# Will this change to a Trainium2 kernel pass its check?

The kernel runs 3 model parts in a row (whispd, granmoe, helium) on the 8 cores of one Trainium2 chip. It is written with Tile and Bass and kept as a source tree under src/, which a build step joins into one file. The check builds it, runs it in the instruction-level simulator with the race detector on, and compares the outputs with a reference. The source before the change passes.

## The change

~~~diff
--- a/src/common/exchange.py
+++ b/src/common/exchange.py
@@ -1,27 +1,33 @@
+from contextlib import contextmanager
 from concourse import bass, mybir
 from concourse.replica_groups import get_hbm_peer
 from src.common.dt import GROUP
-def broadcast(k, dst, src, stream=None, **pattern):
-    with k.tc.collective(replica_groups=GROUP, shared_outs=[dst], sems=1, stream=stream) as cc:
-        inc = cc.remote_dma_broadcast_einops(dst, src, remote_sem=cc.sems[0], **pattern)
-        cc.wait_inc(cc.sems[0], inc, acquire=[dst])
-def all_gather(k, dst, src, pattern, stream=None):
-    broadcast(k, dst, src, stream, repeat=pattern)
-def all_to_all(k, dst, src, pattern, stream=None):
-    broadcast(k, dst, src, stream, rearrange=pattern)
-def to_pair(k, stream, sends):
-    dsts = [dst for dst, _, _ in sends]
-    with k.tc.collective(replica_groups=GROUP, shared_outs=dsts, sems=1, stream=stream) as cc:
-        sem = cc.sems[0]
-        for arm in k.tc.SwitchCoreId([mybir.EngineType.Pool], n=128):
+class Exchange:
+    def __init__(self, cc, dsts):
+        self.cc, self.dsts = cc, dsts
+    def broadcast(self, src, hold=False, **pattern):
+        [dst] = self.dsts
+        inc = self.cc.remote_dma_broadcast_einops(dst, src, remote_sem=self.cc.sems[0], **pattern)
+        self.cc.wait_inc(self.cc.sems[0], inc, acquire=[dst], block_collective=hold)
+    def gather(self, src, pattern, hold=False):
+        self.broadcast(src, hold, repeat=pattern)
+    def scatter(self, src, pattern, hold=False):
+        self.broadcast(src, hold, rearrange=pattern)
+    def to_pair(self, tc, srcs, engines):
+        sem = self.cc.sems[0]
+        for arm in tc.SwitchCoreId([mybir.EngineType.Pool], n=128):
             peer = get_hbm_peer(arm.pa)
-            cc.remote_dma_fused([
+            self.cc.remote_dma_fused([
                 bass.RemoteDMATransfer(
-                    dma_engine_mask=engines & peer.peer_dma_mask,
+                    dma_engine_mask=mask & peer.peer_dma_mask,
                     srcs=[src],
                     dsts=[bass.Dst(dst, rid=peer.peer_routing_id, pnc=peer.peer_pid, write_sem=sem.sem)],
                 )
-                for dst, src, engines in sends
+                for dst, src, mask in zip(self.dsts, srcs, engines, strict=True)
             ])
-        cc.wait_inc(sem, sum(e.bit_count() for _, _, e in sends), acquire=dsts)
+        self.cc.wait_inc(sem, sum(e.bit_count() for e in engines), acquire=self.dsts)
+@contextmanager
+def opened(k, *dsts, stream=None):
+    with k.tc.collective(replica_groups=GROUP, shared_outs=list(dsts), sems=1, stream=stream) as cc:
+        yield Exchange(cc, list(dsts))
 
--- a/src/common/stream.py
+++ b/src/common/stream.py
@@ -5,10 +5,6 @@
     buf: str
     src: object
     part: object = slice(None)
-def pieces(buf, src, width=256):
-    for at in range(0, src.shape[2], width):
-        cols = slice(at, at + width)
-        yield Load(buf, src[:, :, cols], (slice(None), slice(None), cols))
 class Gate(NamedTuple):
     mark: str
 class Stream:
--- a/src/common/transpose.py
+++ b/src/common/transpose.py
@@ -1,5 +1,5 @@
-def blocks(k, out, x, which, rows):
-    x = x[:rows, :].rearrange("t (p c) -> t c p", p=128)
+def blocks(k, out, x, which, rows, major="p"):
+    x = x[:rows, :].rearrange("t (p c) -> t c p" if major == "p" else "t (c p) -> t c p", p=128)
     for i, c in enumerate(which):
         k.nc.tensor.transpose(out[:, i, :rows], x[:, c, :], k["ident"][:rows, :rows])
 
--- a/src/granmoe/loads.py
+++ b/src/granmoe/loads.py
@@ -1,4 +1,4 @@
-from src.common.stream import Gate, Load, pieces
+from src.common.stream import Gate, Load
 def loads(k, parts):
     names = {"g": "gate", "u": "up", "d": "down"}
     for part in parts.split():
@@ -6,7 +6,7 @@
             yield Gate(part[1:-1])
             continue
         src = k.ins[f"granmoe_w_{names[part[0]]}"][int(part[1]), :, :].rearrange("(k p) f -> p k f", p=128)
-        yield from pieces("w" + part, src)
+        yield Load("w" + part, src)
 def gates(k):
     yield Load("gates", k.ins["granmoe_gates"][:, :])
 
--- a/src/granmoe/plan.py
+++ b/src/granmoe/plan.py
@@ -16,7 +16,7 @@
     *[Buf(f"ehT{i}", (128, FT, T), BF16, "g_exp", "g_exp") for i in range(2)],
     Buf("yb", (T, D), BF16, "g_exp", "g_mix"),
     Buf("y5", (128, DT, 24), BF16, "g_mix", "g_mix"),
-    Buf("rx5", (128, 8, DT * 24), BF16, "g_exp", "h_in"),
+    Buf("rx5", (128, 8, DT * 24), BF16, "w_sum", "h_in"),
     Buf("rx6", (128, D), BF16, "g_exp", "h_mix"),
     Buf("sel16", (T, ROWS), BF16, "w_in", "g_mix"),
     Buf("sum16", (128, ROWS), BF16, "w_in", "h_mix"),
--- a/src/granmoe/result.py
+++ b/src/granmoe/result.py
@@ -1,15 +1,10 @@
 from src.common.dt import ALU, F32
-from src.common.exchange import all_gather, all_to_all
 from src.granmoe.config import DT, MIX, ROWS
-def hand_over(k, tokens, bank):
-    n = 24
-    ps = k.banks.tile(bank, (128, DT, n), F32, "y5_ps")
+def tokens(k, which, bank):
+    ps = k.banks.tile(bank, (128, DT, 24), F32, "y5_ps")
     for c in range(DT):
-        k.nc.tensor.matmul(ps[:, c, :], k["yb"][:, c * 128:(c + 1) * 128], k["ident"][:, tokens], start=True, stop=True)
+        k.nc.tensor.matmul(ps[:, c, :], k["yb"][:, c * 128:(c + 1) * 128], k["ident"][:, which], start=True, stop=True)
     k.nc.vector.tensor_copy(k["y5"][:], ps[:])
-    all_gather(k, k["rx5"][:], k["y5"][:].rearrange("p c t -> p (c t)"), "R p n -> S p R n")
-def scatter(k):
-    all_to_all(k, k["rx6"][:], k["yb"][:], "R (S t) d -> S (R t) d", "side")
 def rows(k, bank):
     for n in range(2):
         cols = slice(n * 512, (n + 1) * 512)
@@ -18,7 +13,6 @@
         for lo, hi in ((0, 512),) if n == 0 else ((512, 768), (768, 1024)):
             x = k["x16"][:, lo % 768:lo % 768 + hi - lo]
             k.nc.vector.scalar_tensor_tensor(k["y16"][:, lo:hi], ps[:, lo - 512 * n:hi - 512 * n], MIX, x, ALU.mult, ALU.add)
-def gather(k):
-    all_gather(k, k["rx7"][:], k["y16"][:], "R t d -> S (R t) d", "side")
+def store(k):
     k.nc.sync.dma_start(out=k.outs[1][:, :], in_=k["rx7"][:])
 
--- a/src/helium/out.py
+++ b/src/helium/out.py
@@ -1,6 +1,5 @@
 from concourse import bass
 from src.common.dt import ALU, F32
-from src.common.exchange import all_gather
 from src.common.gemm import chain
 from src.helium.config import B, D, DT, E, G, OUT
 def run(k):
@@ -11,6 +10,6 @@
     first = k.ids.dve % 4 * OUT
     x = k["hxn"][:].rearrange("b c f -> b (c f)")[:, bass.ds(first, OUT)]
     nc.vector.tensor_tensor(k["hy"][:], y[:], x, ALU.add)
-    all_gather(k, k["rx9"][:], k["hy"][:], "R b c -> S b R c")
-    nc.sync.dma_start(out=k.outs[2][:, :], in_=k["rx9"][:].rearrange("b r c -> b (r c)"))
+def store(k):
+    k.nc.sync.dma_start(out=k.outs[2][:, :], in_=k["rx9"][:].rearrange("b r c -> b (r c)"))
 
--- a/src/schedule.py
+++ b/src/schedule.py
@@ -2,7 +2,8 @@
 from src.common import consts, ids, norms, stream, vectors, warm
 from src.common.background import Background
 from src.common.dt import ACT
-from src.common.exchange import all_gather
+from src.common.exchange import opened
+from src.common.stream import Gate
 from src.granmoe import config as gconfig, enter as genter, experts, loads as gloads, plan as gplan, result as gresult, select
 from src.helium import attn, config as hconfig, enter as henter, loads as hloads, out, past, plan as hplan, qkv as hqkv, rope
 from src.whispd import config as wconfig, cross_attn, enter, ffn, loads as wloads, masks, memory, out_proj, plan, qkv, result, self_attn
@@ -16,15 +17,20 @@
     return [*small, *plan.BUFS, *gplan.BUFS, *hplan.BUFS]
 def loads(k):
     yield from wloads.loads(k)
+    yield Gate("mix1")
     yield from hloads.past(k)
-    yield from hloads.weights(k, "kv")
+    yield Gate("keys")
     yield from wloads.second(k)
+    yield Gate("mix2")
     for group in hconfig.VECTORS:
         yield from vectors.loads(k, group)
     yield from gloads.gates(k)
     yield from hloads.trig(k)
-    yield from gloads.loads(k, "g0 u0 d0 g1 u1 d1 g2 u2 d2 g3 u3 d3")
-    yield from hloads.weights(k, "qo")
+    yield from gloads.loads(k, "g0 u0 d0")
+    yield from hloads.weights(k, "k")
+    yield Gate("low")
+    yield from gloads.loads(k, "g1 u1 d1 g2 u2 d2 g3 u3 d3")
+    yield from hloads.weights(k, "vqo")
 def setup(k):
     k.ids = ids.Ids(k.nc)
     k.vec = vectors.Vectors(k, GROUPS)
@@ -33,90 +39,112 @@
     k.nc.scalar.preload_act_table_set(norms.TABLES)
     consts.make(k)
     ids.load(k)
-    warm.run(k, 16, 7)
     k.vec.widen(wconfig.VECTORS[0])
 def late_setup(k):
     g = k.nc.gpsimd
     masks.run(k)
     qkv.set_ones(k, k["v1"])
     g.memset(k["pT1"][:, :, 96:], 0.0)
-    memory.twice(k)
     qkv.set_ones(k, k["cv0"])
     for m in ("mix1", "mix2"):
         g.memset(k[m][64:128, 1, :], 0.0)
+    memory.twice(k)
     enter.residual(k)
+def self_attention(k, bg):
+    with opened(k, k["rx1"][:]) as x:
+        late_setup(k)
+        k.stage("w_qkv")
+        qkv.run(k)
+        k.stage("w_self")
+        self_attn.run(k, bg)
+        k.stage("w_mix1")
+        x.gather(k["mix1"][:], "R p a t -> S p R a t")
+    with opened(k, *memory.key_parts(k, 1), stream="keys") as x:
+        bg.step(7)
+        x.to_pair(k.tc, memory.key_parts(k, 0), memory.ENGINES)
+    k.vec.widen(wconfig.VECTORS[2], 6)
+    k.nc.gpsimd.memset(k["pT2"][:, :, 96:], 0.0)
+def cross_attention(k, bg):
+    with opened(k, *memory.value_parts(k, 1), stream="values") as x:
+        def fill():
+            bg.drain()
+            x.to_pair(k.tc, memory.value_parts(k, 0), memory.ENGINES)
+        k.stage("w_out1")
+        out_proj.run(k, "mix1", "rx1", "woA", "woB", "xb1", "x_1", "h2", "h2T", "whispd_g_c", "whispd_b_c", fill)
+    with opened(k, k["rx2"][:]) as x:
+        k.stage("w_cq")
+        cross_attn.queries(k)
+        select.run(k)
+        k.stage("w_cross")
+        cross_attn.run(k)
+        k.stage("w_mix2")
+        x.gather(k["mix2"][:], "R p a t -> S p R a t")
+    past.zeros(k)
+    past.run(k, (4, 5), (0, 1))
+    warm.run(k, 6, 6)
+def feed_forward(k):
+    with opened(k, k["rx3"][:]) as x:
+        k.stage("w_out2")
+        out_proj.run(k, "mix2", "rx2", "wcoA", "wcoB", "xb2", "x_2", "h3", "h3T", "whispd_g_m", "whispd_b_m", lambda: past.run(k, (6,), (2,)))
+        k.nc.scalar.preload_act_table(ACT.Gelu_apprx_tanh)
+        k.stage("w_up")
+        ffn.up(k)
+        k.nc.scalar.preload_act_table_set(norms.TABLES)
+        k.stage("w_down")
+        ffn.down(k)
+        k.stage("w_sum")
+        x.gather(k["part"][:LOW, :], "R p d -> S p R d", hold=True)
+    with opened(k, k["rx3b"][:], stream="side") as x:
+        x.gather(k["part"][LOW:, :], "R p d -> S p R d")
+    k.vec.widen(hconfig.VECTORS[0], 2)
+    rope.make(k, 3)
+    warm.run(k, 12, 0)
 def whispd(k):
     bg = Background(memory.units(k))
     enter.run(k)
     k.vec.widen(wconfig.VECTORS[1], 4)
-    late_setup(k)
-    k.stage("w_qkv")
-    qkv.run(k)
-    k.stage("w_self")
-    self_attn.run(k, bg)
-    k.stage("w_mix1")
-    all_gather(k, k["rx1"][:], k["mix1"][:], "R p a t -> S p R a t")
-    bg.step(7)
-    memory.send_keys(k)
-    k.vec.widen(wconfig.VECTORS[2])
-    k.nc.gpsimd.memset(k["pT2"][:, :, 96:], 0.0)
-    select.run(k)
-    k.stage("w_out1")
-    def fill():
-        bg.drain()
-        memory.send_values(k)
-    out_proj.run(k, "mix1", "rx1", "woA", "woB", "xb1", "x_1", "h2", "h2T", "whispd_g_c", "whispd_b_c", fill)
-    k.stage("w_cq")
-    cross_attn.queries(k)
-    k.stage("w_cross")
-    cross_attn.run(k)
-    k.stage("w_mix2")
-    all_gather(k, k["rx2"][:], k["mix2"][:], "R p a t -> S p R a t")
-    past.zeros(k)
-    past.run(k, (4, 5), (0, 1))
-    k.stage("w_out2")
-    out_proj.run(k, "mix2", "rx2", "wcoA", "wcoB", "xb2", "x_2", "h3", "h3T", "whispd_g_m", "whispd_b_m", lambda: past.run(k, (6,), (2,)))
-    k.nc.scalar.preload_act_table(ACT.Gelu_apprx_tanh)
-    k.stage("w_up")
-    ffn.up(k)
-    k.nc.scalar.preload_act_table_set(norms.TABLES)
-    k.stage("w_down")
-    ffn.down(k)
-    k.stage("w_sum")
-    all_gather(k, k["rx3"][:], k["part"][:LOW, :], "R p d -> S p R d")
-    all_gather(k, k["rx3b"][:], k["part"][LOW:, :], "R p d -> S p R d", "side")
-    k.vec.widen(hconfig.VECTORS[0], 2)
-    rope.make(k, 3)
-    warm.run(k, 6, 0)
+    self_attention(k, bg)
+    cross_attention(k, bg)
+    feed_forward(k)
 def granmoe(k):
-    k.stage("g_in")
-    genter.run(k, (6, 7))
-    k.stage("g_exp")
-    experts.run(k, lambda: genter.token_norms(k, 4))
-    k.stage("g_mix")
-    gresult.hand_over(k, hconfig.ROWS, 0)
+    with opened(k, k["rx5"][:]) as x:
+        k.stage("g_in")
+        genter.run(k, (6, 7))
+        k.stage("g_exp")
+        experts.run(k, lambda: genter.token_norms(k, 4))
+        k.stage("g_mix")
+        gresult.tokens(k, hconfig.ROWS, 0)
+        x.gather(k["y5"][:].rearrange("p c t -> p (c t)"), "R p n -> S p R n", hold=True)
+    with opened(k, k["rx6"][:], stream="side") as x:
+        x.scatter(k["yb"][:], "R (S t) d -> S (R t) d")
     k.nc.scalar.preload_act_table_set(norms.TABLES)
     result.high(k, 1)
     result.rows(k, 2)
     genter.own_rows(k, 3)
-    gresult.scatter(k)
 def helium(k):
-    k.stage("h_in")
-    henter.run(k)
-    henter.token_norms(k)
-    k.stage("h_qkv")
-    hqkv.run(k)
-    gresult.rows(k, 6)
-    gresult.gather(k)
-    k.stage("h_attn")
-    attn.run(k)
-    k.stage("h_mix")
-    all_gather(k, k["rx8"][:], k["hmix"][:], "R p n -> S p R n")
+    with opened(k, k["rx7"][:], stream="side") as x:
+        k.stage("h_in")
+        henter.run(k)
+        henter.token_norms(k)
+        k.stage("h_qkv")
+        hqkv.run(k)
+        gresult.rows(k, 6)
+        x.gather(k["y16"][:], "R t d -> S (R t) d")
+    with opened(k, k["rx8"][:]) as x:
+        k.stage("h_attn")
+        attn.run(k)
+        k.stage("h_mix")
+        x.gather(k["hmix"][:], "R p n -> S p R n")
+    gresult.store(k)
     henter.natural(k)
-    k.stage("h_out")
-    out.run(k)
+    warm.run(k, 8, 1)
+    with opened(k, k["rx9"][:]) as x:
+        k.stage("h_out")
+        out.run(k)
+        x.gather(k["hy"][:], "R b c -> S b R c")
+    out.store(k)
 def run(k):
-    with k.tc.manual_schedule(engines={EngineType.PE, EngineType.Activation, EngineType.DVE}):
+    with k.tc.manual_schedule(engines={EngineType.PE, EngineType.Activation, EngineType.DVE, EngineType.Pool}):
         setup(k)
         whispd(k)
         granmoe(k)
--- a/src/whispd/config.py
+++ b/src/whispd/config.py
@@ -18,6 +18,6 @@
 VECTORS = [
     Group("vec_in", tuple(Vec(f"whispd_{n}", D) for n in ("g_a", "b_a"))),
     Group("vec_qk", tuple(Vec(f"whispd_b_{n}", COLS, "r") for n in ("q", "k", "ck", "cq"))),
-    Group("vec_w", tuple(Vec(f"whispd_{n}", D) for n in ("g_c", "b_c", "g_m", "b_m", "b_up"))),
+    Group("vec_w", tuple(Vec(f"whispd_{n}", D, "c") for n in ("g_c", "b_c", "g_m", "b_m", "b_up"))),
 ]
 
--- a/src/whispd/cross_attn.py
+++ b/src/whispd/cross_attn.py
@@ -22,7 +22,9 @@
         k = self.k
         s = k.banks.tile(2 * (self.scored % 2), (HALF, 2, 512), F32, "s2_ps")
         for n in range(2):
-            k.nc.tensor.matmul(s[:, n, :384], head(k, "cqA", "cqB", h), keys(k, h, j, n * 384, 384), start=True, stop=True)
+            mm = k.nc.tensor.matmul(s[:, n, :384], head(k, "cqA", "cqB", h), keys(k, h, j, n * 384, 384), start=True, stop=True)
+            if j:
+                k.marks.setdefault("keys", mm)
         k.nc.vector.reduce_max(self.part[:, self.scored:self.scored + 1], s[:, :, :384], axis=XY)
         self.scored += 1
         if j:
--- a/src/whispd/enter.py
+++ b/src/whispd/enter.py
@@ -3,12 +3,12 @@
 from src.common.consts import eps
 from src.common.dt import ACT, ALU, BF16, F32
 from src.whispd.config import HALF, LN_EPS
-def turn(k, h, hT, gain, bias, banks, rows):
+def turn(k, h, hT, gain, bias, banks, rows, major="p"):
     for j in range(2):
         which = range(3 * j, 3 * j + 3)
         t = k.banks.tile(banks[j], (128, 3, rows * len(h)), BF16, "hT_ps")
         for n, one in enumerate(h):
-            transpose.blocks(k, t[:, :, n * rows:(n + 1) * rows], one, which, rows)
+            transpose.blocks(k, t[:, :, n * rows:(n + 1) * rows], one, which, rows, major)
         for i, c in enumerate(which):
             g, b = k.vec.col(gain, c), k.vec.col(bias, c)
             if j:
--- a/src/whispd/ffn.py
+++ b/src/whispd/ffn.py
@@ -5,7 +5,7 @@
     nc = k.nc
     for m in range(KT):
         ps = k.banks.tile(m, (128, HALF), F32, "up_ps")
-        chain(k, ps[:], ((k["wup"][:, c, m::KT], k["h3T"][:, c, :]) for c in range(KT)))
+        chain(k, ps[:], ((k["wup"][:, c, m * 128:(m + 1) * 128], k["h3T"][:, c, :]) for c in range(KT)))
         nc.scalar.activation(k["hidT"][:, m, :], ps[:], ACT.Gelu_apprx_tanh, bias=k.vec.col("whispd_b_up", m))
     nc.gpsimd.tensor_tensor(k["xb3"][:], k["x_2"][:], k["bdown_row"][:], ALU.add)
     nc.gpsimd.tensor_scalar(k["xb3"][:], k["xb3"][:], 0.25, None, ALU.mult)
--- a/src/whispd/loads.py
+++ b/src/whispd/loads.py
@@ -1,5 +1,5 @@
 from src.common import vectors
-from src.common.stream import Load, pieces
+from src.common.stream import Load
 from src.whispd.config import COLS, HALF, KT, LOW, VECTORS
 def wide(w):
     return w[:, :].rearrange("(p c) n -> p c n", c=KT)
@@ -31,12 +31,12 @@
     for part, src in zip("AB", heads(w["o"])):
         yield Load(f"wo{part}", src)
     yield from vectors.loads(k, later)
-    yield Load("wcq", wide(w["cq"]))
+    yield Load("wcq", rows(w["cq"]))
 def second(k):
     yield row(k, "co", HALF)
     for part, src in zip("AB", heads(k.ins["whispd_w_co"])):
-        yield from pieces(f"wco{part}", src)
+        yield Load(f"wco{part}", src)
     yield row(k, "down", HALF)
-    yield from pieces("wup", wide(k.ins["whispd_w_up"]))
-    yield from pieces("wdown", wide(k.ins["whispd_w_down"]))
+    for n in ("up", "down"):
+        yield Load(f"w{n}", rows(k.ins[f"whispd_w_{n}"]))
 
--- a/src/whispd/memory.py
+++ b/src/whispd/memory.py
@@ -1,6 +1,5 @@
 from src.common import transpose
 from src.common.dt import ACT, BF16, F32
-from src.common.exchange import to_pair
 from src.common.gemm import chain
 from src.whispd.config import COLS, E, KT
 from src.whispd.qkv import make_values
@@ -44,9 +43,9 @@
         values(k, i, RING[ring % 4])
         ring += 1
         yield
-def send_keys(k):
-    to_pair(k, "keys", [(k[f"ck{n}1"][:], k[f"ck{n}0"][:], e) for n, e in (("A", 0x00FF), ("B", 0xFF00))])
-def send_values(k):
-    parts = ((slice(0, 3), 0x00FF), (slice(3, 6), 0xFF00))
-    to_pair(k, "values", [(k["cv1"][:, s, :, :], k["cv0"][:, s, :, :], e) for s, e in parts])
+ENGINES = (0x00FF, 0xFF00)
+def key_parts(k, j):
+    return [k[f"ck{n}{j}"][:] for n in "AB"]
+def value_parts(k, j):
+    return [k[f"cv{j}"][:, s, :, :] for s in (slice(0, 3), slice(3, 6))]
 
--- a/src/whispd/out_proj.py
+++ b/src/whispd/out_proj.py
@@ -22,5 +22,5 @@
         norms.row_stats(k, k[x][:, cols], 1, stats, n)
     fill()
     norms.center(k, k[h][:], k[x][:], stats[:], mv[:], rstd[:], eps(k, LN_EPS, HALF))
-    turn(k, [k[h]], k[hT], gain, bias, (2, 3), HALF)
+    turn(k, [k[h]], k[hT], gain, bias, (2, 3), HALF, "c")
 
~~~

## Review

No result has been printed yet; the diff moves sends into opened collectives, adds Gate entries, makes Pool manually scheduled and changes the rx5 interval. Which files make up src/, so that the stream, plan and exchange sides can be opened?

~~~text
$ wc -l src/*
    1 src/NAME
  206 src/build.py
   43 src/common/arena.py
    9 src/common/background.py
    9 src/common/banks.py
   21 src/common/consts.py
   13 src/common/ctx.py
   15 src/common/dt.py
   26 src/common/exchange.py
    6 src/common/gemm.py
   18 src/common/ids.py
   15 src/common/norms.py
    9 src/common/order.py
   13 src/common/softmax.py
   44 src/common/stream.py
    4 src/common/transpose.py
   67 src/common/vectors.py
    5 src/common/warm.py
    9 src/granmoe/config.py
   35 src/granmoe/enter.py
   35 src/granmoe/experts.py
   11 src/granmoe/loads.py
   26 src/granmoe/plan.py
   23 src/granmoe/result.py
   11 src/granmoe/select.py
   31 src/helium/attn.py
   14 src/helium/config.py
   38 src/helium/enter.py
   10 src/helium/loads.py
   15 src/helium/out.py
   11 src/helium/past.py
   39 src/helium/plan.py
   26 src/helium/qkv.py
   17 src/helium/rope.py
    9 src/main.py
  123 src/schedule.py
   22 src/whispd/config.py
   51 src/whispd/cross_attn.py
   32 src/whispd/enter.py
   17 src/whispd/ffn.py
   41 src/whispd/loads.py
   18 src/whispd/masks.py
   51 src/whispd/memory.py
   12 src/whispd/mix.py
   25 src/whispd/out_proj.py
   59 src/whispd/plan.py
   28 src/whispd/qkv.py
   19 src/whispd/result.py
   38 src/whispd/self_attn.py
 1420 total
~~~

The list shows 49 files, with src/common/stream.py at 44 lines and src/common/arena.py at 43. The Gate entries are new in the load order, so the question is how Stream treats a Gate, a mark and a missing mark.

~~~text
$ cat -n src/common/stream.py | sed -n '1,44p'
1	from typing import NamedTuple
2	from src.common import order
3	RING = 24
4	class Load(NamedTuple):
5	    buf: str
6	    src: object
7	    part: object = slice(None)
8	def pieces(buf, src, width=256):
9	    for at in range(0, src.shape[2], width):
10	        cols = slice(at, at + width)
11	        yield Load(buf, src[:, :, cols], (slice(None), slice(None), cols))
12	class Gate(NamedTuple):
13	    mark: str
14	class Stream:
15	    def __init__(self, k, loads):
16	        self.k, self.loads, self.next, self.count = k, list(loads), 0, 0
17	        self.held = None
18	        self.sems = [k.tc.alloc_semaphore(f"load{i}") for i in range(RING)]
19	    def advance(self):
20	        k = self.k
21	        while self.next < len(self.loads):
22	            one = self.loads[self.next]
23	            if isinstance(one, Gate):
24	                if one.mark not in k.marks:
25	                    return
26	                self.held = k.marks[one.mark]
27	                self.next += 1
28	                continue
29	            if not k.arena.open(one.buf):
30	                return
31	            first = self.next
32	            while self.next < len(self.loads) and getattr(self.loads[self.next], "buf", None) == one.buf:
33	                self.next += 1
34	            self.issue(self.loads[first:self.next])
35	    def issue(self, parts):
36	        k, sem = self.k, self.sems[self.count % RING]
37	        self.count += 1
38	        tile = k[parts[0].buf]
39	        with k.tc.tile_critical(name=f"load_{parts[0].buf}", done={(sem, 16 * len(parts)): [tile[:]]}) as section:
40	            for one in parts:
41	                k.nc.sync.dma_start(out=tile[one.part], in_=one.src).then_inc(sem, 16)
42	        if self.held is not None:
43	            order.after(k, section, self.held, "loads wait for the exchange")
44	            self.held = None
~~~

Stream.advance (lines 19 to 34) returns at a Gate whose mark is absent, and issue (lines 42 to 44) adds order.after for a held mark. How does the arena open a buffer, and place bytes, in src/common/arena.py?

~~~text
$ cat -n src/common/arena.py | sed -n '1,43p'
1	from typing import NamedTuple
2	from src.common.dt import nbytes
3	LIMIT = 200 * 1024
4	STEP = 64
5	class Buf(NamedTuple):
6	    name: str
7	    shape: tuple
8	    dtype: object
9	    first: str
10	    last: str
11	def lay_out(bufs, stages):
12	    at = {s: i for i, s in enumerate(stages)}
13	    span = {b.name: (at[b.first], at[b.last], -(-nbytes(b.shape, b.dtype) // STEP) * STEP) for b in bufs}
14	    assert len(span) == len(bufs), "two buffers of one name"
15	    placed, offsets = [], {}
16	    for b in sorted(bufs, key=lambda b: (span[b.name][0] - span[b.name][1], -span[b.name][2])):
17	        first, last, size = span[b.name]
18	        assert first <= last, b
19	        busy = sorted((o, o + n) for o, n, f, l in placed if f <= last and first <= l)
20	        o = 0
21	        for lo, hi in busy:
22	            if o + size <= lo:
23	                break
24	            o = max(o, hi)
25	        placed.append((o, size, first, last))
26	        offsets[b.name] = o
27	    top = max(o + n for o, n, _, _ in placed)
28	    assert top <= LIMIT, f"SBUF plan takes {top} of {LIMIT} bytes"
29	    return offsets, top
30	class Arena:
31	    def __init__(self, pool, bufs, stages):
32	        self.pool, self.bufs, self.tiles = pool, {b.name: b for b in bufs}, {}
33	        self.at = {s: i for i, s in enumerate(stages)}
34	        self.now = 0
35	        self.offsets, self.top = lay_out(bufs, stages)
36	    def open(self, name):
37	        return self.at[self.bufs[name].first] <= self.now
38	    def __getitem__(self, name):
39	        b = self.bufs[name]
40	        assert self.at[b.first] <= self.now <= self.at[b.last], f"{name} is used outside its stages ({b.first} to {b.last})"
41	        if name not in self.tiles:
42	            self.tiles[name] = self.pool.tile(list(b.shape), b.dtype, name=name, offset=self.offsets[name])
43	        return self.tiles[name]
~~~

What does the short file common/ctx.py hold, that decides stage?

~~~text
$ grep -rnE . src/common/ctx.py
1:from src.common.arena import Arena
2:from src.common.banks import Banks
3:class Ctx:
4:    def __init__(self, tc, ins, outs, sbuf, psum, bufs, stages):
5:        self.tc, self.nc, self.ins, self.outs = tc, tc.nc, ins, outs
6:        self.arena = Arena(sbuf, bufs, stages)
7:        self.banks = Banks(psum)
8:        self.marks = {}
9:    def __getitem__(self, name):
10:        return self.arena[name]
11:    def stage(self, name):
12:        self.arena.now = self.arena.at[name]
13:        self.stream.advance()
~~~

Arena.__getitem__ (line 40) asserts the stage interval. The opened calls touch rx tiles earlier; do the intervals in src/whispd/plan.py admit that?

~~~text
$ cat -n src/whispd/plan.py | sed -n '1,59p'
1	from src.common.arena import Buf
2	from src.common.dt import BF16, F32
3	from src.whispd.config import COLS, D, E, HALF, HEADS, KT, LOW, S
4	BUFS = [
5	    Buf("x2", (HALF, 2, D), BF16, "w_in", "w_in"),
6	    Buf("h1", (HALF, 2, D), BF16, "w_in", "w_in"),
7	    Buf("h1T", (128, KT, 2 * HALF), BF16, "w_in", "w_qkv"),
8	    *[Buf(n, (128, KT, COLS), BF16, "w_in", "w_qkv") for n in ("wq", "wk", "wv")],
9	    Buf("bv_row", (1, COLS), BF16, "w_in", "w_qkv"),
10	    Buf("qA", (128, HALF), BF16, "w_qkv", "w_self"),
11	    Buf("qB", (64, HALF), BF16, "w_qkv", "w_self"),
12	    Buf("kA", (128, 2 * HALF), BF16, "w_qkv", "w_self"),
13	    Buf("kB", (64, 2 * HALF), BF16, "w_qkv", "w_self"),
14	    Buf("v1", (HALF, 2, HEADS, E + 1), BF16, "w_in", "w_self"),
15	    *[Buf(n, (HALF, 2, HALF), BF16, "w_in", "w_self") for n in ("mask", "maskT")],
16	    Buf("diag1", (HALF, 3, HALF), BF16, "w_self", "w_self"),
17	    Buf("pT1", (HALF, 6, 128), BF16, "w_in", "w_self"),
18	    Buf("mixn1", (HALF, COLS), BF16, "w_self", "w_self"),
19	    Buf("mix1", (128, 2, HALF), BF16, "w_in", "w_mix1"),
20	    Buf("rx1", (128, 8, 2, HALF), BF16, "w_in", "w_out1"),
21	    Buf("woA", (128, 4, D), BF16, "w_in", "w_out1"),
22	    Buf("woB", (64, 4, D), BF16, "w_in", "w_out1"),
23	    *[Buf(n, (HALF, D), BF16, "w_in", "w_up") for n in ("bo_row", "bco_row", "bdown_row")],
24	    Buf("xb1", (HALF, D), F32, "w_in", "w_out1"),
25	    Buf("x_1", (HALF, D), F32, "w_out1", "w_cq"),
26	    Buf("h2", (HALF, D), BF16, "w_out1", "w_out1"),
27	    Buf("h2T", (128, KT, HALF), BF16, "w_out1", "w_cq"),
28	    *[Buf(n, (128, KT, COLS), BF16, "w_in", {"wcq": "w_cq", "wck": "w_out1", "wcv": "w_cross"}[n]) for n in ("wcq", "wck", "wcv")],
29	    Buf("bcv_row", (1, COLS), BF16, "w_in", "w_cross"),
30	    *[Buf(f"mem{i}", (128, 3, D), BF16, "w_in", "w_mix1") for i in range(2)],
31	    Buf("memT", (128, KT, S // 2), BF16, "w_in", "w_cross"),
32	    Buf("wck2", (128, KT, 128), BF16, "w_in", "w_out1"),
33	    Buf("bck2", (128, 1), F32, "w_in", "w_out1"),
34	    *[Buf(f"{n}{i}", (128, S // 2), BF16, "w_in", "w_cross") for n in ("ckA", "ckB") for i in range(2)],
35	    *[Buf(f"cv{i}", (128, 6, HEADS, E + 1), BF16, "w_in", "w_cross") for i in range(2)],
36	    Buf("cqA", (128, HALF), BF16, "w_cq", "w_cross"),
37	    Buf("cqB", (64, HALF), BF16, "w_cq", "w_cross"),
38	    Buf("diag2", (HALF, 3, HALF), BF16, "w_cross", "w_cross"),
39	    Buf("pT2", (128, 36, 128), BF16, "w_mix1", "w_cross"),
40	    Buf("mixn2", (HALF, COLS), BF16, "w_cross", "w_cross"),
41	    Buf("mix2", (128, 2, HALF), BF16, "w_in", "w_mix2"),
42	    Buf("rx2", (128, 8, 2, HALF), BF16, "w_in", "w_out2"),
43	    Buf("wcoA", (128, 4, D), BF16, "w_in", "w_out2"),
44	    Buf("wcoB", (64, 4, D), BF16, "w_in", "w_out2"),
45	    Buf("xb2", (HALF, D), F32, "w_cq", "w_out2"),
46	    Buf("x_2", (HALF, D), F32, "w_out2", "w_up"),
47	    Buf("h3", (HALF, D), BF16, "w_out2", "w_out2"),
48	    Buf("h3T", (128, KT, HALF), BF16, "w_out2", "w_up"),
49	    Buf("xb3", (HALF, D), F32, "w_up", "w_down"),
50	    Buf("wup", (128, KT, D), BF16, "w_in", "w_up"),
51	    Buf("wdown", (128, KT, D), BF16, "w_in", "w_down"),
52	    Buf("hidT", (128, KT, HALF), BF16, "w_up", "w_down"),
53	    Buf("part", (HALF, D), BF16, "w_in", "w_sum"),
54	    Buf("y0Tb", (128, KT, 64), BF16, "g_mix", "g_mix"),
55	    Buf("y0", (128, D), BF16, "g_mix", "g_mix"),
56	    Buf("y0b", (64, D), BF16, "g_mix", "g_mix"),
57	    Buf("rx3", (LOW, 8, D), BF16, "w_mix2", "g_in"),
58	    Buf("rx3b", (HALF - LOW, 8, D), BF16, "w_mix2", "g_mix"),
59	]
~~~

How does src/whispd/out_proj.py set its mark and use the fill call, against the new Gates mix1 and mix2?

~~~text
$ cat -n src/whispd/out_proj.py | sed -n '1,25p'
1	from concourse import bass
2	from src.common import norms
3	from src.common.consts import eps
4	from src.common.dt import ALU, F32
5	from src.common.gemm import chain
6	from src.whispd.config import D, GROUPS, HALF, LN_EPS
7	from src.whispd.enter import turn
8	def run(k, mark, rx, wA, wB, residual, x, h, hT, gain, bias, fill):
9	    mine = k[rx][:].rearrange("p (g h) a t -> p h g a t", h=2)[:, bass.ds(k.ids.pe % 2, 1), :, :, :]
10	    mine = mine.rearrange("p o g a t -> p (o g) a t")
11	    stats = k.small.tile([HALF, 2, 6], F32, name=f"st_{x}")
12	    mv = k.small.tile([HALF, 2], F32, name=f"mv_{x}")
13	    rstd = k.small.tile([HALF, 1], F32, name=f"rs_{x}")
14	    for n in range(2):
15	        cols = slice(n * 384, (n + 1) * 384)
16	        ps = k.banks.tile(n, (HALF, 384), F32, "o_ps")
17	        pairs = [(mine[:, g, 0, :], k[wA][:, g, cols]) for g in range(GROUPS)]
18	        pairs += [(mine[0:64, g, 1, :], k[wB][:, g, cols]) for g in range(GROUPS)]
19	        first = chain(k, ps[:], pairs)
20	        k.marks.setdefault(mark, first)
21	        k.nc.vector.tensor_tensor(k[x][:, cols], ps[:], k[residual][:, cols], ALU.add)
22	        norms.row_stats(k, k[x][:, cols], 1, stats, n)
23	    fill()
24	    norms.center(k, k[h][:], k[x][:], stats[:], mv[:], rstd[:], eps(k, LN_EPS, HALF))
25	    turn(k, [k[h]], k[hT], gain, bias, (2, 3), HALF)
~~~

The change loads wcq, wup and wdown through rows in place of wide. How do rows, wide, heads and first loads in src/whispd/loads.py map weight rows onto partitions?

~~~text
$ cat -n src/whispd/loads.py | sed -n '1,41p'
1	from src.common import vectors
2	from src.common.stream import Load, pieces
3	from src.whispd.config import COLS, HALF, KT, LOW, VECTORS
4	def wide(w):
5	    return w[:, :].rearrange("(p c) n -> p c n", c=KT)
6	def rows(w):
7	    return w[:, :].rearrange("(k p) n -> p k n", p=128)
8	def row(k, name, parts=128):
9	    return Load(f"b{name}_row", k.ins[f"whispd_b_{name}"][:].partition_broadcast(parts))
10	def heads(w):
11	    w = w[:, :].rearrange("(g j) n -> j g n", j=COLS)
12	    return w[:128], w[128:]
13	def loads(k):
14	    w = {n: k.ins[f"whispd_w_{n}"] for n in ("q", "k", "v", "o", "cq", "ck", "cv")}
15	    x, mem = k.ins["whispd_x"], rows(k.ins["whispd_mem"])
16	    inward, qk, later = VECTORS
17	    yield Load("x2", x[:2 * LOW, :].rearrange("(i t) d -> t i d", i=2), slice(0, LOW))
18	    yield Load("x2", x[2 * LOW:, :].rearrange("(i t) d -> t i d", i=2), slice(LOW, HALF))
19	    yield from vectors.loads(k, inward)
20	    for n in "qk":
21	        yield Load(f"w{n}", wide(w[n]))
22	    yield from vectors.loads(k, qk)
23	    yield Load("wv", wide(w["v"]))
24	    yield row(k, "v", 1)
25	    for i in range(2):
26	        yield Load(f"mem{i}", mem[:, 3 * i:3 * i + 3, :])
27	    yield Load("wck", wide(w["ck"]))
28	    yield row(k, "o", HALF)
29	    yield Load("wcv", wide(w["cv"]))
30	    yield row(k, "cv", 1)
31	    for part, src in zip("AB", heads(w["o"])):
32	        yield Load(f"wo{part}", src)
33	    yield from vectors.loads(k, later)
34	    yield Load("wcq", wide(w["cq"]))
35	def second(k):
36	    yield row(k, "co", HALF)
37	    for part, src in zip("AB", heads(k.ins["whispd_w_co"])):
38	        yield from pieces(f"wco{part}", src)
39	    yield row(k, "down", HALF)
40	    yield from pieces("wup", wide(k.ins["whispd_w_up"]))
41	    yield from pieces("wdown", wide(k.ins["whispd_w_down"]))
~~~

Loads after Gate keys wait for a mark set in w_cross, so bco_row, wco, bdown and wup come at w_mix2 at the earliest. How are queries, scores and xb2 handled in src/whispd/cross_attn.py, where the keys mark is set?

~~~text
$ cat -n src/whispd/cross_attn.py | sed -n '1,51p'
1	from src.common import softmax
2	from src.common.dt import ALU, F32, XY
3	from src.whispd.config import COLS, HALF, SCALE
4	from src.whispd.mix import divide, turn
5	from src.whispd.qkv import V, project
6	from src.whispd.self_attn import head
7	def queries(k):
8	    k.nc.gpsimd.tensor_tensor(k["xb2"][:], k["x_1"][:], k["bco_row"][:], ALU.add)
9	    for j, (name, cols, rows) in enumerate((("cqA", slice(0, 128), 128), ("cqB", slice(128, COLS), 64))):
10	        ps = k.banks.tile(j, (rows, HALF), F32, "cq_ps")
11	        project(k, ps[:], k["wcq"], cols, k["h2T"], slice(0, HALF))
12	        k.nc.vector.tensor_scalar(k[name][:], ps[:], k.vec.col("whispd_b_cq", j, rows), None, ALU.add)
13	def keys(k, h, j, at, n):
14	    return (k[f"ckB{j}"][0:64, :] if h == 2 else k[f"ckA{j}"][64 * h:64 * h + 64, :])[:, at:at + n]
15	class Heads:
16	    def __init__(self, k):
17	        self.k, self.scored = k, 0
18	        self.part = k.small.tile([HALF, 6], F32, name="max2_part")
19	        self.mx = k.small.tile([HALF, 3], F32, name="max2")
20	        self.pv = k.banks.tile(7, (128, 3, V), F32, "pv2_ps")
21	    def scores(self, h, j):
22	        k = self.k
23	        s = k.banks.tile(2 * (self.scored % 2), (HALF, 2, 512), F32, "s2_ps")
24	        for n in range(2):
25	            k.nc.tensor.matmul(s[:, n, :384], head(k, "cqA", "cqB", h), keys(k, h, j, n * 384, 384), start=True, stop=True)
26	        k.nc.vector.reduce_max(self.part[:, self.scored:self.scored + 1], s[:, :, :384], axis=XY)
27	        self.scored += 1
28	        if j:
29	            softmax.row_max(k, self.mx[:, h:h + 1], self.part[:, 2 * h:2 * h + 2])
30	            softmax.neg_diag(k, k["diag2"][:, h, :], self.mx[:, h:h + 1], HALF)
31	    def weights(self, h, n):
32	        k = self.k
33	        st = k.banks.tile(4 + n, (128, 4, HALF), F32, "st2_ps")
34	        softmax.shift(k, st[:], k["diag2"][:, h:h + 1, :].to_broadcast([HALF, 4, HALF]), 128, start=True)
35	        for i in range(4):
36	            j, t = divmod(4 * n + i, 6)
37	            k.nc.tensor.matmul(st[:, i, :], keys(k, h, j, t * 128, 128), head(k, "cqA", "cqB", h), start=False, stop=i == 3)
38	        softmax.exp(k, k["pT2"][:, 12 * h + 4 * n:12 * h + 4 * n + 4, :HALF], st[:], SCALE)
39	    def mix(self, h, n):
40	        k = self.k
41	        for i in range(4 * n, 4 * n + 4):
42	            k.nc.tensor.matmul(self.pv[:, h, :], k["pT2"][:, 12 * h + i, :], k[f"cv{i // 6}"][:, i % 6, h, :], start=i == 0, stop=i == 11)
43	        if n == 2:
44	            divide(k, k["mixn2"], self.pv[:, h, :], h)
45	ORDER = "s00 s01 s10 w00 w01 w02 s11 m00 m01 m02 s20 w10 w11 w12 s21 m10 m11 m12 w20 w21 w22 m20 m21 m22"
46	def run(k):
47	    heads = Heads(k)
48	    steps = {"s": heads.scores, "w": heads.weights, "m": heads.mix}
49	    for step in ORDER.split():
50	        steps[step[0]](int(step[1]), int(step[2]))
51	    turn(k, k["mix2"], k["mixn2"], (0, 2))
~~~

cross_attn.py line 8 reads bco_row on Pool at w_cq, while that load now stands behind Gate keys, marked at w_cross. Where do the libraries treat a tile read before it is written, at build or in simulation?

~~~text
$ grep -rnE 'uninit|unwritten|never written|not written|before (it|being|any) (is )?writ|no writer|read before|without a writ' lib/concourse
(library or docs, not printed)
~~~

Which lines in src/ name bco_row or build the row load for it, so that any other writer of bco_row would show?

~~~text
$ grep -rnE 'bco_row|_row|row\(k|second\(|wloads' src
src/schedule.py:8:from src.whispd import config as wconfig, cross_attn, enter, ffn, loads as wloads, masks, memory, out_proj, plan, qkv, result, self_attn
src/schedule.py:18:    yield from wloads.loads(k)
src/schedule.py:21:    yield from wloads.second(k)
src/schedule.py:101:    genter.own_rows(k, 3)
src/whispd/cross_attn.py:8:    k.nc.gpsimd.tensor_tensor(k["xb2"][:], k["x_1"][:], k["bco_row"][:], ALU.add)
src/whispd/masks.py:8:    row = k.small.tile([HALF, 2, HALF], F32, name="token_row")
src/whispd/plan.py:9:    Buf("bv_row", (1, COLS), BF16, "w_in", "w_qkv"),
src/whispd/plan.py:23:    *[Buf(n, (HALF, D), BF16, "w_in", "w_up") for n in ("bo_row", "bco_row", "bdown_row")],
src/whispd/plan.py:29:    Buf("bcv_row", (1, COLS), BF16, "w_in", "w_cross"),
src/whispd/enter.py:32:    k.nc.gpsimd.tensor_tensor(k["xb1"][:], own, k["bo_row"][:], ALU.add)
src/whispd/memory.py:30:    make_values(k, ps[:], [k["memT"][:, c, i * 128:(i + 1) * 128] for c in range(KT)], k["wcv"], k["bcv_row"])
src/whispd/ffn.py:10:    nc.gpsimd.tensor_tensor(k["xb3"][:], k["x_2"][:], k["bdown_row"][:], ALU.add)
src/whispd/loads.py:8:def row(k, name, parts=128):
src/whispd/loads.py:9:    return Load(f"b{name}_row", k.ins[f"whispd_b_{name}"][:].partition_broadcast(parts))
src/whispd/loads.py:24:    yield row(k, "v", 1)
src/whispd/loads.py:28:    yield row(k, "o", HALF)
src/whispd/loads.py:30:    yield row(k, "cv", 1)
src/whispd/loads.py:35:def second(k):
src/whispd/loads.py:36:    yield row(k, "co", HALF)
src/whispd/loads.py:39:    yield row(k, "down", HALF)
src/whispd/qkv.py:27:        make_values(k, v[:, i, :], [hT[:, c, i * HALF:(i + 1) * HALF] for c in range(KT)], k["wv"], k["bv_row"])
src/granmoe/enter.py:30:def own_rows(k, bank):
~~~

src/whispd/loads.py line 36 is the one load of bco_row; bass_interp_rust.pyi line 453 shows a simulator check for unwritten bytes, on by default. What does that check do, in lib/concourse/bass_interp_rust.pyi around line 453, and which reads does it cover?

~~~text
$ cat -n lib/concourse/bass_interp_rust.pyi | sed -n '445,475p'
(library or docs, not printed)
~~~

With check_uninitialized_reads at its default of True, the shadow memory check raises when a read meets unwritten bytes or those of another tensor, by its stub's lines 461 to 464. Does src/whispd/memory.py hold bank 6 across the steps that now surround widen of VECTORS[2] in bank 6?

~~~text
$ cat -n src/whispd/memory.py | sed -n '1,51p'
1	from src.common import transpose
2	from src.common.dt import ACT, BF16, F32
3	from src.common.exchange import to_pair
4	from src.common.gemm import chain
5	from src.whispd.config import COLS, E, KT
6	from src.whispd.qkv import make_values
7	TILES = 6
8	RING = (4, 5, 6, 7)
9	def turn(k, i, bank):
10	    t = k.banks.tile(bank, (128, KT, 128), BF16, "memT_ps")
11	    transpose.blocks(k, t, k[f"mem{i // 3}"][:, i % 3, :], range(KT), 128)
12	    out = k["memT"][:, :, i * 128:(i + 1) * 128]
13	    (k.nc.scalar.copy if i < 4 else k.nc.vector.tensor_copy)(out, t[:])
14	def keys(k, n, part, bank):
15	    cols = slice(n * 384, (n + 1) * 384)
16	    ps = k.banks.tile(bank, (128, 384), F32, "ck_ps")
17	    if part == 0:
18	        chain(k, ps[:], ((k["wck"][:, c, 0:128], k["memT"][:, c, cols]) for c in range(KT)))
19	        k.nc.scalar.activation(k["ckA0"][:, cols], ps[:], ACT.Identity, bias=k.vec.col("whispd_b_ck"))
20	    else:
21	        chain(k, ps[:], ((k["wck2"][:, c, :], k["memT"][:, c, cols]) for c in range(KT)))
22	        k.nc.scalar.activation(k["ckB0"][:, cols], ps[:], ACT.Identity, bias=k["bck2"][:])
23	def twice(k):
24	    for j in range(2):
25	        k.nc.gpsimd.tensor_copy(k["wck2"][:, :, 64 * j:64 * j + 64], k["wck"][:, :, 128:COLS])
26	    k.nc.gpsimd.tensor_copy(k["bck2"][0:64, :], k.vec.col("whispd_b_ck", 1, 64))
27	    k.nc.gpsimd.tensor_copy(k["bck2"][64:128, :], k.vec.col("whispd_b_ck", 1, 64))
28	def values(k, i, bank):
29	    ps = k.banks.tile(bank, (128, COLS), F32, "cv_ps")
30	    make_values(k, ps[:], [k["memT"][:, c, i * 128:(i + 1) * 128] for c in range(KT)], k["wcv"], k["bcv_row"])
31	    k.nc.scalar.copy(k["cv0"][:, i, :, :E], ps[:].rearrange("p (h e) -> p h e", e=E))
32	def units(k):
33	    ring = 0
34	    for n in range(2):
35	        for i in range(3 * n, 3 * n + 3):
36	            turn(k, i, RING[ring % 4])
37	            ring += 1
38	            yield
39	        for part in range(2):
40	            keys(k, n, part, RING[ring % 4])
41	            ring += 1
42	            yield
43	    for i in range(TILES):
44	        values(k, i, RING[ring % 4])
45	        ring += 1
46	        yield
47	def send_keys(k):
48	    to_pair(k, "keys", [(k[f"ck{n}1"][:], k[f"ck{n}0"][:], e) for n, e in (("A", 0x00FF), ("B", 0xFF00))])
49	def send_values(k):
50	    parts = ((slice(0, 3), 0x00FF), (slice(3, 6), 0xFF00))
51	    to_pair(k, "values", [(k["cv1"][:, s, :, :], k["cv0"][:, s, :, :], e) for s, e in parts])
~~~

memory.py lines 32 to 46 finish each bank use before a yield, so bank 6 is free at that widen. Does the check stop at the Pool read of bco_row at w_cq, as the printed lines suggest?

## Verdict

1. The change puts Gates mix1, keys, mix2 and low into schedule.loads. Stream.advance (stream.py 19-34) runs at k.stage (ctx.py 11-13) and returns at a Gate whose mark is absent.
2. Before, no Gate stood ahead of wloads.second, whose first load is bco_row (loads.py 36; plan.py 23 opens it at w_in), so it was issued before cross_attn.py 8 read it on Pool.
3. Now mark mix1 is set in out_proj.py 20 during w_out1. At stage w_cq the stream passes mix1 and gets no further than Gate keys. That mark comes from scores with j=1, after stage w_cross, so bco_row is issued at stage w_mix2 at the earliest.
4. cross_attn.queries reads bco_row at w_cq, traced before its load. Tile likely orders the later load behind the read, as an overwrite. Nothing has written the tile by then: loads.py 36 is its one load. With check_uninitialized_reads at its default of True, ShadowMemory raises when a read meets unwritten bytes or those of another tensor (bass_interp_rust.pyi 461-464). This risk weighs most and comes out as a bad read.
5. Closed: bank 6 at the widen, since memory.py 32-46 ends each bank use before its yield; the stage intervals of rx1, rx2 and rx3 (whispd/plan.py 20, 42, 57), which arena.py 40 asserts, admit the earlier opening.
6. Open: the SBUF total with rx5 from w_sum (arena.py 28), Pool's fixed order, and a build refusal of an unwritten read, of which no printed line speaks. They weigh less.

Forecast: bad read.

## The check

~~~text
tile_stack_whispd_granmoe_helium.py: 47 modules, 1286 lines
E   concourse.bass_interp.WorkerFailure: Worker process crashed during simulation: 1 (exit code 1), 2 (exit code 1), 6 (exit code 1), 8 (exit code 1)
E   Worker 1 raised RuntimeError: Attempt to read data for sbuf tensor bco_row_882 (id: 78) accessed memory that's uninitialized [len(self.mem_ids) = 178]
E   caused by RuntimeError: in instruction I-883: OpDebugInfo(OpDebugInfoData { op_name: None, tensorizer_id: None, filename: Some("tile_stack_whispd_granmoe_helium.py"), lineno: Some(825), bass_funcname: Some("whispd_cross_attn__queries"), kernel_name: Some("test_tile_stack_whispd_granmoe_helium:timed_kernel"), 
E   (The other workers' errors are in this exception's `raised`, and on stderr.)
1 failed
~~~

## Finding the cause

Worker 1 stopped at I-883, whispd_cross_attn__queries reading bco_row, uninitialized, as forecast. What are the exact lines of the changed src/whispd/loads.py around the bco_row row load and the last load of loads?

~~~text
$ cat -n src/whispd/loads.py | sed -n '13,42p'
13	def loads(k):
14	    w = {n: k.ins[f"whispd_w_{n}"] for n in ("q", "k", "v", "o", "cq", "ck", "cv")}
15	    x, mem = k.ins["whispd_x"], rows(k.ins["whispd_mem"])
16	    inward, qk, later = VECTORS
17	    yield Load("x2", x[:2 * LOW, :].rearrange("(i t) d -> t i d", i=2), slice(0, LOW))
18	    yield Load("x2", x[2 * LOW:, :].rearrange("(i t) d -> t i d", i=2), slice(LOW, HALF))
19	    yield from vectors.loads(k, inward)
20	    for n in "qk":
21	        yield Load(f"w{n}", wide(w[n]))
22	    yield from vectors.loads(k, qk)
23	    yield Load("wv", wide(w["v"]))
24	    yield row(k, "v", 1)
25	    for i in range(2):
26	        yield Load(f"mem{i}", mem[:, 3 * i:3 * i + 3, :])
27	    yield Load("wck", wide(w["ck"]))
28	    yield row(k, "o", HALF)
29	    yield Load("wcv", wide(w["cv"]))
30	    yield row(k, "cv", 1)
31	    for part, src in zip("AB", heads(w["o"])):
32	        yield Load(f"wo{part}", src)
33	    yield from vectors.loads(k, later)
34	    yield Load("wcq", rows(w["cq"]))
35	def second(k):
36	    yield row(k, "co", HALF)
37	    for part, src in zip("AB", heads(k.ins["whispd_w_co"])):
38	        yield Load(f"wco{part}", src)
39	    yield row(k, "down", HALF)
40	    for n in ("up", "down"):
41	        yield Load(f"w{n}", rows(k.ins[f"whispd_w_{n}"]))
~~~

Does the changed src/schedule.py, lines 16 to 35 and the cross_attention function, place Gate keys between the past and second, with w_cq before the keys mark?

~~~text
$ cat -n src/schedule.py | sed -n '16,85p'
16	    small = [*consts.bufs("w_in", "end"), *ids.bufs("w_in", "end"), *vectors.bufs(GROUPS, "w_in", "h_in")]
17	    return [*small, *plan.BUFS, *gplan.BUFS, *hplan.BUFS]
18	def loads(k):
19	    yield from wloads.loads(k)
20	    yield Gate("mix1")
21	    yield from hloads.past(k)
22	    yield Gate("keys")
23	    yield from wloads.second(k)
24	    yield Gate("mix2")
25	    for group in hconfig.VECTORS:
26	        yield from vectors.loads(k, group)
27	    yield from gloads.gates(k)
28	    yield from hloads.trig(k)
29	    yield from gloads.loads(k, "g0 u0 d0")
30	    yield from hloads.weights(k, "k")
31	    yield Gate("low")
32	    yield from gloads.loads(k, "g1 u1 d1 g2 u2 d2 g3 u3 d3")
33	    yield from hloads.weights(k, "vqo")
34	def setup(k):
35	    k.ids = ids.Ids(k.nc)
36	    k.vec = vectors.Vectors(k, GROUPS)
37	    k.stream = stream.Stream(k, loads(k))
38	    k.stage("w_in")
39	    k.nc.scalar.preload_act_table_set(norms.TABLES)
40	    consts.make(k)
41	    ids.load(k)
42	    k.vec.widen(wconfig.VECTORS[0])
43	def late_setup(k):
44	    g = k.nc.gpsimd
45	    masks.run(k)
46	    qkv.set_ones(k, k["v1"])
47	    g.memset(k["pT1"][:, :, 96:], 0.0)
48	    qkv.set_ones(k, k["cv0"])
49	    for m in ("mix1", "mix2"):
50	        g.memset(k[m][64:128, 1, :], 0.0)
51	    memory.twice(k)
52	    enter.residual(k)
53	def self_attention(k, bg):
54	    with opened(k, k["rx1"][:]) as x:
55	        late_setup(k)
56	        k.stage("w_qkv")
57	        qkv.run(k)
58	        k.stage("w_self")
59	        self_attn.run(k, bg)
60	        k.stage("w_mix1")
61	        x.gather(k["mix1"][:], "R p a t -> S p R a t")
62	    with opened(k, *memory.key_parts(k, 1), stream="keys") as x:
63	        bg.step(7)
64	        x.to_pair(k.tc, memory.key_parts(k, 0), memory.ENGINES)
65	    k.vec.widen(wconfig.VECTORS[2], 6)
66	    k.nc.gpsimd.memset(k["pT2"][:, :, 96:], 0.0)
67	def cross_attention(k, bg):
68	    with opened(k, *memory.value_parts(k, 1), stream="values") as x:
69	        def fill():
70	            bg.drain()
71	            x.to_pair(k.tc, memory.value_parts(k, 0), memory.ENGINES)
72	        k.stage("w_out1")
73	        out_proj.run(k, "mix1", "rx1", "woA", "woB", "xb1", "x_1", "h2", "h2T", "whispd_g_c", "whispd_b_c", fill)
74	    with opened(k, k["rx2"][:]) as x:
75	        k.stage("w_cq")
76	        cross_attn.queries(k)
77	        select.run(k)
78	        k.stage("w_cross")
79	        cross_attn.run(k)
80	        k.stage("w_mix2")
81	        x.gather(k["mix2"][:], "R p a t -> S p R a t")
82	    past.zeros(k)
83	    past.run(k, (4, 5), (0, 1))
84	    warm.run(k, 6, 6)
85	def feed_forward(k):
~~~

Does the changed src/whispd/cross_attn.py set the keys mark in scores, after queries has read bco_row, so that the load can only follow that read?

~~~text
$ cat -n src/whispd/cross_attn.py | sed -n '7,34p'
7	def queries(k):
8	    k.nc.gpsimd.tensor_tensor(k["xb2"][:], k["x_1"][:], k["bco_row"][:], ALU.add)
9	    for j, (name, cols, rows) in enumerate((("cqA", slice(0, 128), 128), ("cqB", slice(128, COLS), 64))):
10	        ps = k.banks.tile(j, (rows, HALF), F32, "cq_ps")
11	        project(k, ps[:], k["wcq"], cols, k["h2T"], slice(0, HALF))
12	        k.nc.vector.tensor_scalar(k[name][:], ps[:], k.vec.col("whispd_b_cq", j, rows), None, ALU.add)
13	def keys(k, h, j, at, n):
14	    return (k[f"ckB{j}"][0:64, :] if h == 2 else k[f"ckA{j}"][64 * h:64 * h + 64, :])[:, at:at + n]
15	class Heads:
16	    def __init__(self, k):
17	        self.k, self.scored = k, 0
18	        self.part = k.small.tile([HALF, 6], F32, name="max2_part")
19	        self.mx = k.small.tile([HALF, 3], F32, name="max2")
20	        self.pv = k.banks.tile(7, (128, 3, V), F32, "pv2_ps")
21	    def scores(self, h, j):
22	        k = self.k
23	        s = k.banks.tile(2 * (self.scored % 2), (HALF, 2, 512), F32, "s2_ps")
24	        for n in range(2):
25	            mm = k.nc.tensor.matmul(s[:, n, :384], head(k, "cqA", "cqB", h), keys(k, h, j, n * 384, 384), start=True, stop=True)
26	            if j:
27	                k.marks.setdefault("keys", mm)
28	        k.nc.vector.reduce_max(self.part[:, self.scored:self.scored + 1], s[:, :, :384], axis=XY)
29	        self.scored += 1
30	        if j:
31	            softmax.row_max(k, self.mx[:, h:h + 1], self.part[:, 2 * h:2 * h + 2])
32	            softmax.neg_diag(k, k["diag2"][:, h, :], self.mx[:, h:h + 1], HALF)
33	    def weights(self, h, n):
34	        k = self.k
~~~

Does check.log show the same bco_row tile, and no other name, for the other crashed workers?

~~~text
$ grep -rnE 'uninitialized|Attempt to read|RaceCondition|SemaphoreRace' check.log
33:RuntimeError: Attempt to read data for sbuf tensor bco_row_882 (id: 78) accessed memory that's uninitialized [len(self.mem_ids) = 178]
51:RuntimeError: Attempt to read data for sbuf tensor bco_row_882 (id: 78) accessed memory that's uninitialized [len(self.mem_ids) = 178]
69:RuntimeError: Attempt to read data for sbuf tensor bco_row_882 (id: 78) accessed memory that's uninitialized [len(self.mem_ids) = 178]
87:RuntimeError: Attempt to read data for sbuf tensor bco_row_882 (id: 78) accessed memory that's uninitialized [len(self.mem_ids) = 178]
102:E   Worker 1 raised RuntimeError: Attempt to read data for sbuf tensor bco_row_882 (id: 78) accessed memory that's uninitialized [len(self.mem_ids) = 178]
~~~

check.log lines 33 to 102 name bco_row in each report, and cross_attn.py lines 25 to 27 set the keys mark after queries has read it. Does the kernel pass once the bco_row load stands ahead of Gate mix1, as the last of wloads.loads?

The reports name bco_row, uninitialized; worker 1's names instruction I-883 of whispd_cross_attn__queries, where cross_attn.py line 8 reads that tile in a Pool addition. The change put Gate keys (schedule.py line 22) ahead of wloads.second, whose first load is bco_row (loads.py line 36). Stream.advance returns at a Gate without its mark, and the keys mark is set by the j=1 matmul of scores (cross_attn.py lines 25 to 27) during w_cross. At stage w_cq (schedule.py lines 75 and 76) the stream therefore stops at that Gate and queries reads bco_row first; its load is issued at w_mix2 (line 80). The patch moves this one row to the end of wloads.loads, ahead of Gate mix1, and leaves the large weights behind Gate keys.

~~~diff
--- a/src/whispd/loads.py
+++ b/src/whispd/loads.py
@@ -32,8 +32,8 @@
         yield Load(f"wo{part}", src)
     yield from vectors.loads(k, later)
     yield Load("wcq", rows(w["cq"]))
+    yield row(k, "co", HALF)
 def second(k):
-    yield row(k, "co", HALF)
     for part, src in zip("AB", heads(k.ins["whispd_w_co"])):
         yield Load(f"wco{part}", src)
     yield row(k, "down", HALF)
~~~

The read of bco_row at w_cq should find its load done, and the uninitialized error should go away. The other gated loads read so far, wco, bdown_row, wup and wdown, are issued at w_mix2, ahead of their readers, so the check likely passes.

~~~text
tile_stack_whispd_granmoe_helium.py: 47 modules, 1286 lines
Relative error of output 0 in the simulator: 4.667e-03
Relative error of output 1 in the simulator: 4.865e-03
Relative error of output 2 in the simulator: 5.770e-03
1 passed
~~~

The fix was run again with one part left out at a time (lines of the changed kernel):
- src/whispd/loads.py:35: needed; without it: E   AssertionError: Releasing unallocated Tile BassTileRelease(name='I-2341', opcode='TileRelease', engine=EngineType.SP, debug=OpDebugInfo(op_name=None, tensorizer_id=None, filename='
- src/whispd/loads.py:36: not needed, the check passes without it.

What is left of the fix, which passes:

~~~diff
--- a/src/whispd/loads.py
+++ b/src/whispd/loads.py
@@ -32,6 +32,7 @@
         yield Load(f"wo{part}", src)
     yield from vectors.loads(k, later)
     yield Load("wcq", rows(w["cq"]))
+    yield row(k, "co", HALF)
 def second(k):
     yield row(k, "co", HALF)
     for part, src in zip("AB", heads(k.ins["whispd_w_co"])):
~~~

## Why

The change put Gate keys in schedule.py's loads ahead of wloads.second, whose first load is bco_row. Stream.advance in stream.py returns at a Gate whose mark is absent, and cross_attn.py's scores sets the keys mark during w_cross. So at w_cq the stream stood at that Gate, queries read bco_row on Pool, and its load was traced at w_mix2. The changed kernel's run raised "uninitialized" for bco_row in whispd_cross_attn__queries. With a bco_row load at the end of wloads.loads, ahead of Gate mix1, the check passed, whether or not the load in second stayed as well. In these runs, the read of bco_row failed where its first load was traced after that read, and held where a load of bco_row was traced before it.

Read before the verdict: src/common/stream.py:1-44, src/common/arena.py:1-43, src/whispd/plan.py:1-59, src/whispd/out_proj.py:1-25, src/whispd/loads.py:1-41, src/whispd/cross_attn.py:1-51, lib/concourse/bass_interp_rust.pyi:445-475, src/whispd/memory.py:1-51.
